# Will this change to a Trainium2 kernel pass its check?

The kernel runs 3 model parts in a row (f5, fnetb, gmlpl) on the 8 cores of one Trainium2 chip. It is written with Tile and Bass and kept as a source tree under src/, which a build step joins into one file. The check builds it, runs it in the instruction-level simulator with the race detector on, and compares the outputs with a reference. The source before the change passes.

## The change

~~~diff
--- a/src/common/exchange.py
+++ b/src/common/exchange.py
@@ -14,15 +14,6 @@
         return buf
     def gather(self, name, in_, pattern, **sizes):
         return self._send(name, [(self.buffers[name][:], in_, pattern)], "repeat", sizes)
-    def gather_packed(self, name, src, n_rows, w, sets, lo=0, width=None):
-        buf, moves = self.buffers[name], []
-        width = width or 128 // n_rows * w
-        for i, s in enumerate(sets):
-            for piece in range(lo // w, -(-(lo + width) // w)):
-                a, b = max(lo, piece * w), min(lo + width, piece * w + w)
-                row = piece * n_rows + 32 * s
-                moves.append((buf[:, 2 * i:2 * i + 2, a - lo:b - lo], src[row:row + 32, a - piece * w:b - piece * w], "R (p q) c -> S (R p) q c"))
-        return self._send(name, moves, "repeat", {"p": 16})
     def gather_rows(self, name, rows, sets=(0,)):
         buf = self.buffers[name]
         moves = [(buf[:, 2 * i:2 * i + 2, :], rows[32 * s:32 * s + 32, :], "R (p q) c -> S (R p) q c") for i, s in enumerate(sets)]
--- a/src/fnetb/config.py
+++ b/src/fnetb/config.py
@@ -31,7 +31,7 @@
                  (f"{_t}_hidT", 1536, _a, _b), (f"{_t}_part", 3072, _a, _b), (f"{_t}_tmp", 768, _a, _b)]
         PLAN += norms.plan(f"ln_b{_s}{_g}", 4, _a, _b)
 for _g in range(2):
-    PLAN += [(f"x1_all{_g}", 3072, "start", "fn1_mix"), (f"y1_g{_g}", 384, "fn1_ffn", "end"), (f"y1_all{_g}", 3072, "fn1_mix", "end")]
+    PLAN += [(f"x1_all{_g}", 3072, "start", "fn1_mix"), (f"y1_g{_g}", 384, "fn1_ffn", "end"), (f"y1_rows{_g}", 1536, "fn1_ffn", "end"), (f"y1_all{_g}", 3072, "fn1_mix", "end")]
 for _w in WEIGHTS:
     PLAN += _w.plan()
 
--- a/src/fnetb/ffn.py
+++ b/src/fnetb/ffn.py
@@ -26,7 +26,10 @@
         out = env.sb(f"y1_g{g}", [128, W])
         norm.apply([(0, out[:])], *args)
         yield out
-        ex.gather_packed(f"y1_all{g}", out, 32, W, (0,))
+        result = env.sb(f"y1_rows{g}", [32, C.D])
+        for c in range(4):
+            nc.scalar.copy(result[:, W * c:W * c + W], out[32 * c:32 * c + 32, :])
+        ex.gather_rows(f"y1_all{g}", result[:])
 def store(env, ex, g):
     env.nc.sync.dma_start(env.outs[1][256 * g:256 * g + 256, :].rearrange("(p q) c -> p q c", q=2), ex[f"y1_all{g}"][:])
 
~~~

## Review

The diff replaces gather_packed by gather_rows in src/fnetb/ffn.py and adds tiles y1_rows0 and y1_rows1 of 1536 bytes to PLAN in src/fnetb/config.py. Where else do gather_packed, gather_rows, y1_all, y1_g and y1_rows occur in src, and does any other caller still need the removed method?

~~~text
$ grep -rnE 'gather_packed|gather_rows|y1_all|y1_g|y1_rows|fn1_ffn|fn1_mix' src
src/gmlpl/config.py:14:    ("wpos", 1024, "f5_out", "gm_mix"), ("wposT", 1024, "fn1_mix", "gm_mix"), ("bpos", 512, "f5_out", "gm_mix"),
src/gmlpl/config.py:16:    ("b_s", 768, "f5_out", "gm_mix"), ("in_tmp", 1024, "fn1_ffn", "gm_in"), ("h_rows", 2048, "fn1_ffn", "gm_in"),
src/gmlpl/config.py:17:    ("h_all", 4096, "fn1_mix", "gm_in"), ("gm_xT", 4096, "gm_in", "gm_in"), ("side", 1536, "gm_in", "gm_mix"),
src/gmlpl/config.py:18:    ("side_st", 64, "gm_in", "gm_mix"), ("side_row", 512, "gm_in", "gm_mix"), ("side_got", 512, "fn1_mix", "gm_mix"),
src/gmlpl/config.py:21:    ("gm_part", 4096, "gm_out", "gm_out"), ("gm_got", 4096, "fn1_mix", "gm_out"), ("y2", 2048, "gm_out", "gm_out"),
src/gmlpl/config.py:22:    ("y2_all", 4096, "fn1_mix", "end"),
src/gmlpl/config.py:23:] + norms.plan("ln_in", 4, "fn1_ffn", "gm_in")
src/gmlpl/leave.py:18:    every = ex.gather_rows("y2_all", y[:], (0,))
src/gmlpl/enter.py:21:    return ex.gather_rows("h_all", h[:])
src/schedule.py:12:          "fn0_mix", "fn0_ffn", "f5_early", "fn1_mix", "fn1_ffn", "fn1_early", "gm_in", "gm_mix", "gm_out", "end"]
src/schedule.py:33:                tail(env, ex, mixing.run(env, 1, *x, ("fn1_mix",)), late, early)
src/schedule.py:35:    env.enter("fn1_ffn")
src/common/exchange.py:17:    def gather_packed(self, name, src, n_rows, w, sets, lo=0, width=None):
src/common/exchange.py:26:    def gather_rows(self, name, rows, sets=(0,)):
src/fnetb/config.py:11:COS_D = Blocks("cd", 6, D, 3, "f5_att", "fn1_mix")
src/fnetb/config.py:12:SIN_D = Blocks("sd", 6, D, 3, "f5_att", "fn1_mix")
src/fnetb/config.py:18:LAST_BUFFERS = {f"{name}{g}": GATHERED for g in (1, 0) for name in ("m1_all", "m1_got", "y1_all")}
src/fnetb/config.py:20:    ("ct_rows", 1024, "f5_out", "f5_ffn"), ("st_rows", 1024, "f5_out", "f5_ffn"), ("ct", 1024, "f5_out", "fn1_mix"),
src/fnetb/config.py:21:    ("x_next", 1536, "fn0_ffn", "fn1_mix"),
src/fnetb/config.py:23:for _s, _m, _end in ((0, "fn0_mix", "f5_early"), (1, "fn1_mix", "gm_mix")):
src/fnetb/config.py:27:        _a, _b = (("fn0_ffn", "f5_early"), ("fn1_ffn", "gm_mix" if _g == 0 else "fn1_ffn"))[_s]
src/fnetb/config.py:28:        _first = "start" if _s == 0 else "fn1_mix"
src/fnetb/config.py:34:    PLAN += [(f"x1_all{_g}", 3072, "start", "fn1_mix"), (f"y1_g{_g}", 384, "fn1_ffn", "end"), (f"y1_all{_g}", 3072, "fn1_mix", "end")]
src/fnetb/ffn.py:7:    every = ex.gather_rows(f"m{sub}_all{g}", x1[32 * g:32 * g + 32, :])
src/fnetb/ffn.py:24:        yield ex.gather_rows(f"x1_all{g}", rows)
src/fnetb/ffn.py:26:        out = env.sb(f"y1_g{g}", [128, W])
src/fnetb/ffn.py:29:        ex.gather_packed(f"y1_all{g}", out, 32, W, (0,))
src/fnetb/ffn.py:31:    env.nc.sync.dma_start(env.outs[1][256 * g:256 * g + 256, :].rearrange("(p q) c -> p q c", q=2), ex[f"y1_all{g}"][:])
src/f5/config.py:49:    ("y_late_all", 6144, "start", "f5_early"), ("y_late_end", 2048, "fn1_mix", "gm_in"), ("y_early_all", 4096, "fn1_mix", "gm_in"),
src/f5/layer.py:67:    every = ex.gather_rows("y_late_all", y_late[:, 0:768], (0, 1))
src/f5/layer.py:74:    ex.gather_rows("y_early_all", y_early[:], (0,))
src/f5/layer.py:75:    ex.gather_rows("y_late_end", y_late[:, 768:1024], (0, 1))
~~~

In src the printed lines show gather_packed called at src/fnetb/ffn.py:29 and defined at src/common/exchange.py:17, with no other caller. Following the definition: what does _send wait for, on which queue does it copy the source, and how do gather_rows and gather_packed map rows and columns into the buffer?

~~~text
$ cat -n src/common/exchange.py | sed -n '1,60p'
1	from contextlib import contextmanager
2	from src.common.cores import ALL
3	class Round:
4	    def __init__(self, env, cc, buffers):
5	        self.env, self.cc, self.buffers = env, cc, buffers
6	        self.sems = dict(zip(buffers, cc.sems))
7	    def __getitem__(self, name):
8	        return self.buffers[name]
9	    def _send(self, name, transfers, how, sizes):
10	        buf = self.buffers[name]
11	        inc = sum(self.cc.remote_dma_broadcast_einops(out, in_, remote_sem=self.sems[name], sizes=sizes or None, **{how: pattern})
12	                  for out, in_, pattern in transfers)
13	        self.cc.wait_inc(self.sems[name], inc, acquire=[buf[:]])
14	        return buf
15	    def gather(self, name, in_, pattern, **sizes):
16	        return self._send(name, [(self.buffers[name][:], in_, pattern)], "repeat", sizes)
17	    def gather_packed(self, name, src, n_rows, w, sets, lo=0, width=None):
18	        buf, moves = self.buffers[name], []
19	        width = width or 128 // n_rows * w
20	        for i, s in enumerate(sets):
21	            for piece in range(lo // w, -(-(lo + width) // w)):
22	                a, b = max(lo, piece * w), min(lo + width, piece * w + w)
23	                row = piece * n_rows + 32 * s
24	                moves.append((buf[:, 2 * i:2 * i + 2, a - lo:b - lo], src[row:row + 32, a - piece * w:b - piece * w], "R (p q) c -> S (R p) q c"))
25	        return self._send(name, moves, "repeat", {"p": 16})
26	    def gather_rows(self, name, rows, sets=(0,)):
27	        buf = self.buffers[name]
28	        moves = [(buf[:, 2 * i:2 * i + 2, :], rows[32 * s:32 * s + 32, :], "R (p q) c -> S (R p) q c") for i, s in enumerate(sets)]
29	        return self._send(name, moves, "repeat", {"p": 16})
30	    def scatter(self, name, in_):
31	        buf = self.buffers[name]
32	        flat = "p a b -> p (a b)"
33	        return self._send(name, [(buf[:].rearrange(flat), in_.rearrange(flat), "R (S p) f -> S (R p) f")], "rearrange", {})
34	@contextmanager
35	def round_of(env, shapes):
36	    buffers = {name: env.sb(name, *spec) for name, spec in shapes.items()}
37	    with env.tc.collective(replica_groups=ALL, shared_outs=[b[:] for b in buffers.values()], sems=len(buffers)) as cc:
38	        yield Round(env, cc, buffers)
~~~

The earlier grep placed the changed call at src/fnetb/ffn.py:29, and the diff shows it behind the yield that follows y1_g. Continuing from that hunk: what shapes do W, the norm and the earlier gather have, and what does the generator around the yields hand to its caller?

~~~text
$ cat -n src/fnetb/ffn.py | sed -n '1,35p'
1	from src.common import norms, packed, split
2	from src.fnetb import config as C
3	W = C.D // 4
4	def run(env, ex, sub, g, x1, banks, in_steps=False, keep_warm=0):
5	    nc, w = env.nc, env.w
6	    tag = f"fn{sub}{g}"
7	    every = ex.gather_rows(f"m{sub}_all{g}", x1[32 * g:32 * g + 32, :])
8	    yield
9	    block = split.block_in_steps if in_steps else split.block
10	    part = yield from block(env, tag, every, w[f"wup{sub}"], w[f"bup{sub}"], w[f"wdown{sub}"], C.D, banks[0:4])
11	    got = ex.scatter(f"m{sub}_got{g}", part[:])
12	    yield
13	    ps = env.ps(f"{tag}_down", banks[4])
14	    own = lambda c: packed.row_picks(env.consts.ident, x1, range(32 * g, 32 * g + 32), W * c, W)
15	    split.fold(env, ps, got, C.D, w[f"bdown{sub}"], own)
16	    norm = norms.Norm(env, f"ln_b{sub}{g}", 4, C.EPS, banks[1], keep_warm)
17	    norm.measure(ps[:, 0:W])
18	    norm.root()
19	    affine, tmp = w[f"aff{sub}"], env.fp(f"{tag}_tmp", [128, W])
20	    args = ps[:, 0:W], affine["gb"][:], affine["bb"][:], tmp[:]
21	    if sub == 0:
22	        rows = env.x_next[32 * g:32 * g + 32, :]
23	        norm.apply(norms.rows_of(rows, 4, W), *args)
24	        yield ex.gather_rows(f"x1_all{g}", rows)
25	    else:
26	        out = env.sb(f"y1_g{g}", [128, W])
27	        norm.apply([(0, out[:])], *args)
28	        yield out
29	        ex.gather_packed(f"y1_all{g}", out, 32, W, (0,))
30	def store(env, ex, g):
31	    env.nc.sync.dma_start(env.outs[1][256 * g:256 * g + 256, :].rearrange("(p q) c -> p q c", q=2), ex[f"y1_all{g}"][:])
~~~

The earlier grep showed fn1_ffn in src/schedule.py at lines 12 and 35. Following env.enter there: in what order do the stages run, when are the y1 generators resumed, and when are they stored?

~~~text
$ cat -n src/schedule.py | sed -n '1,62p'
1	from src.common import consts
2	from src.common.arena import Arena
3	from src.common.env import Env
4	from src.common.exchange import round_of
5	from src.common.order import run as run_to_end
6	from src.common.stream import Stream
7	from src.common.warm import warm
8	from src.f5 import config as f5_config, layer as f5
9	from src.fnetb import config as fnetb_config, layer as fnetb, mixing
10	from src.gmlpl import config as gmlpl_config, layer as gmlpl, tables as gmlpl_tables
11	STAGES = ["start", "x0", "x1", "f5_mod", "f5_front", "f5_qkv", "f5_att", "f5_out", "f5_norm", "f5_ffn",
12	          "fn0_mix", "fn0_ffn", "f5_early", "fn1_mix", "fn1_ffn", "fn1_early", "gm_in", "gm_mix", "gm_out", "end"]
13	LIMIT = 212800
14	def run(tc, ins, outs):
15	    plan = consts.PLAN + f5_config.PLAN + fnetb_config.PLAN + gmlpl_config.PLAN
16	    with tc.sbuf_pool(name="sbuf", bufs=1) as sbuf, tc.psum_pool(name="psum", bufs=1) as psum:
17	        env = Env(tc, ins, outs, Arena(sbuf, psum, plan, STAGES, LIMIT))
18	        env.stream = Stream(env)
19	        biases = {**f5.BIASES, **fnetb.BIASES, **gmlpl.BIASES}
20	        rows = [("f5_mod", name, lambda env, n=name: env.stream.row(n, env.ins[biases[n]])) for name in biases]
21	        late = [("f5_out", "late consts", lambda env: env.consts.late(env))]
22	        env.loads = f5.HEAD + rows + f5.LOADS + late + fnetb.LOADS + gmlpl.LOADS
23	        with tc.manual_schedule():
24	            with round_of(env, {**f5_config.BUFFERS, **fnetb_config.FIRST_BUFFERS}) as ex:
25	                env.consts = consts.Consts(env, lambda: env.enter("start"))
26	                env.enter("x0")
27	                env.enter("x1")
28	                every, late, early = f5.run(env, ex)
29	                fillers = (lambda: (f5.store_late(env, every), warm(env, 8)), lambda: env.enter("f5_early"))
30	                x = fnetb.first(env, ex, lambda s: every[:, s, :], [every], late, fillers)
31	                early = run_to_end(early)
32	            with round_of(env, {**f5_config.REST_BUFFERS, **fnetb_config.LAST_BUFFERS, **gmlpl_config.BUFFERS}) as ex:
33	                tail(env, ex, mixing.run(env, 1, *x, ("fn1_mix",)), late, early)
34	def tail(env, ex, x1, late, early):
35	    env.enter("fn1_ffn")
36	    hot, cold = fnetb.last(env, ex, 1, x1, (0, 1, 2, 3, 4)), fnetb.last(env, ex, 0, x1, (5, 6, 0, 1, 5))
37	    next(hot)
38	    next(cold)
39	    env.w["pos"] = gmlpl_tables.token_weights(env, *env.w["gm_pos"])
40	    warm(env, 12)
41	    next(hot)
42	    next(cold)
43	    y1 = next(hot)
44	    gm = gmlpl.run(env, ex, y1)
45	    next(gm)
46	    next(cold)
47	    f5.send_rest(ex, late, early)
48	    next(gm)
49	    next(hot, None)
50	    next(gm)
51	    f5.store_rest(env, ex)
52	    next(gm)
53	    next(cold)
54	    next(cold, None)
55	    for g in (1, 0):
56	        fnetb.store_set(env, ex, g)
57	    next(gm, None)
~~~

The exchange lines showed one transfer per entry of sets in gather_rows, so one with the default sets, and wait_inc acquiring the buffer; ffn.py shows out has 128 partitions; tail resumes hot at schedule.py:49 and cold at 54. Following Arena from schedule.py:17: how does src/common/arena.py place PLAN tiles, decide lifetimes by stage, and refuse an overflow of LIMIT?

~~~text
$ cat -n src/common/arena.py | sed -n '1,60p'
1	import random
2	from concourse import mybir
3	ALIGN = 32
4	BANK = 2048
5	def fit(plan, stages, order):
6	    placed, out = [], {}
7	    for i in order:
8	        name, size, first, last = plan[i]
9	        a, b = stages.index(first), stages.index(last)
10	        size, at = -(-size // ALIGN) * ALIGN, 0
11	        for lo, hi, x, y in sorted(placed):
12	            if x <= b and a <= y and lo < at + size and at < hi:
13	                at = hi
14	        placed.append((at, at + size, a, b))
15	        out[name] = at
16	    return out, max(hi for _, hi, _, _ in placed)
17	def solve(plan, stages, limit):
18	    assert len({e[0] for e in plan}) == len(plan), "two entries share a name"
19	    assert all(stages.index(a) <= stages.index(b) for _, _, a, b in plan), "an entry ends before it starts"
20	    for seed in range(200):
21	        rnd = random.Random(seed)
22	        weight = [e[1] * (1 + (0.5 * rnd.random() if seed else 0)) for e in plan]
23	        out, end = fit(plan, stages, sorted(range(len(plan)), key=lambda i: -weight[i]))
24	        if end <= limit:
25	            return out
26	    raise AssertionError(f"no fit within {limit}; bytes per stage: {peaks(plan, stages)}")
27	def peaks(plan, stages):
28	    return {s: sum(size for _, size, a, b in plan if stages.index(a) <= i <= stages.index(b)) for i, s in enumerate(stages)}
29	class Arena:
30	    def __init__(self, sbuf, psum, plan, stages, limit):
31	        self.sbuf, self.psum = sbuf, psum
32	        self.offsets = solve(plan, stages, limit)
33	        self.sizes = {name: size for name, size, _, _ in plan}
34	    def tile(self, name, shape, dtype):
35	        words = 1
36	        for n in shape[1:]:
37	            words *= n
38	        size = words * mybir.dt.size(dtype)
39	        assert size <= self.sizes[name], f"{name}: {size} bytes, {self.sizes[name]} planned"
40	        return self.sbuf.tile(shape, dtype, name=name, offset=self.offsets[name])
41	    def bank(self, name, first, shape=(128, 512), dtype=mybir.dt.float32):
42	        return self.psum.tile(list(shape), dtype, name=name, offset=first * BANK)
~~~

The lines showed that solve orders the entries by falling size for seed 0 and by size times a random factor between 1 and 1.5 for later seeds, that fit avoids only entries whose planned stages overlap, and that solve tries up to 200 seeds against 212800 before it raises. Following those entry sizes and stages: which literal PLAN entries does src print, in order to see what is live from fn1_ffn to end beside the two y1_rows?

~~~text
$ grep -rnE '", *[0-9]+, *("|_)|PLAN *\+?= |plan\(|Blocks\(|Rows\(' src
src/gmlpl/config.py:8:WSIDE = Blocks("wside", 8, MINE, 8, "f5_out", "gm_in")
src/gmlpl/config.py:9:WGATE = Blocks("wgate", 8, MINE, 8, "f5_out", "gm_in")
src/gmlpl/config.py:10:WOUT = Blocks("wout", 3, D, 3, "f5_norm", "gm_out")
src/gmlpl/config.py:13:PLAN = [
src/gmlpl/config.py:14:    ("wpos", 1024, "f5_out", "gm_mix"), ("wposT", 1024, "fn1_mix", "gm_mix"), ("bpos", 512, "f5_out", "gm_mix"),
src/gmlpl/config.py:15:    ("g_in", 512, "f5_out", "gm_in"), ("b_in", 512, "f5_out", "gm_in"), ("g_s", 768, "f5_out", "gm_mix"),
src/gmlpl/config.py:16:    ("b_s", 768, "f5_out", "gm_mix"), ("in_tmp", 1024, "fn1_ffn", "gm_in"), ("h_rows", 2048, "fn1_ffn", "gm_in"),
src/gmlpl/config.py:17:    ("h_all", 4096, "fn1_mix", "gm_in"), ("gm_xT", 4096, "gm_in", "gm_in"), ("side", 1536, "gm_in", "gm_mix"),
src/gmlpl/config.py:18:    ("side_st", 64, "gm_in", "gm_mix"), ("side_row", 512, "gm_in", "gm_mix"), ("side_got", 512, "fn1_mix", "gm_mix"),
src/gmlpl/config.py:19:    ("side_ev", 384, "gm_in", "gm_mix"), ("side_mv", 32, "gm_in", "gm_mix"), ("side_rs", 32, "gm_in", "gm_mix"), ("side_tmp", 1536, "gm_mix", "gm_mix"),
src/gmlpl/config.py:20:    ("side_n", 1536, "gm_mix", "gm_mix"), ("gateT", 1536, "gm_in", "gm_mix"), ("zT", 1536, "gm_mix", "gm_out"),
src/gmlpl/config.py:21:    ("gm_part", 4096, "gm_out", "gm_out"), ("gm_got", 4096, "fn1_mix", "gm_out"), ("y2", 2048, "gm_out", "gm_out"),
src/gmlpl/config.py:22:    ("y2_all", 4096, "fn1_mix", "end"),
src/gmlpl/config.py:23:] + norms.plan("ln_in", 4, "fn1_ffn", "gm_in")
src/gmlpl/config.py:25:    PLAN += _w.plan()
src/common/stream.py:51:    def plan(self):
src/common/consts.py:6:PLAN = [
src/common/consts.py:7:    ("picks", 4 * WIDTH, "start", "end"), ("ident", 256, "start", "end"), ("ones", 1024, "start", "end"),
src/common/consts.py:8:    ("ones_f", 64, "start", "end"), ("zeros", 1024, "start", "end"), ("minus_half", 32, "start", "end"),
src/common/consts.py:9:    ("fold_f", 256, "f5_out", "f5_ffn"), ("fold", 128, "f5_out", "end"), *((name, size, "start", "end") for name, size in BIAS_BYTES.items()),
src/common/ffn.py:81:def plan(tag, width, hidden, first, last):
src/common/norms.py:32:def plan(tag, groups, first, last):
src/fnetb/config.py:11:COS_D = Blocks("cd", 6, D, 3, "f5_att", "fn1_mix")
src/fnetb/config.py:12:SIN_D = Blocks("sd", 6, D, 3, "f5_att", "fn1_mix")
src/fnetb/config.py:13:WUP = [Blocks(f"wup{s}", 6, MINE, 6, ("f5_out", "f5_norm")[s], ("f5_early", "gm_mix")[s]) for s in range(2)]
src/fnetb/config.py:14:WDOWN = [Blocks(f"wdown{s}", 3, D, 3, ("f5_out", "f5_norm")[s], ("f5_early", "gm_mix")[s]) for s in range(2)]
src/fnetb/config.py:19:PLAN = [
src/fnetb/config.py:20:    ("ct_rows", 1024, "f5_out", "f5_ffn"), ("st_rows", 1024, "f5_out", "f5_ffn"), ("ct", 1024, "f5_out", "fn1_mix"),
src/fnetb/config.py:21:    ("x_next", 1536, "fn0_ffn", "fn1_mix"),
src/fnetb/config.py:24:    PLAN += [(f"uT{_s}", 1536, _m, _m), (f"fn_tmp{_s}", 1536, _m, _m), (f"m_rows{_s}", 1536, _m, _end)] + norms.plan(f"ln_a{_s}", G, _m, _m)
src/fnetb/config.py:25:    PLAN += [(f"{_k}_a{_s}", 768, "f5_out", _m) for _k in "gb"] + [(f"{_k}_b{_s}", 384, "f5_out", _end) for _k in "gb"]
src/fnetb/config.py:30:        PLAN += [(f"m{_s}_all{_g}", 3072, _first, _b), (f"m{_s}_got{_g}", 3072, _first, _b), (f"{_t}_xT", 3072, _a, _b),
src/fnetb/config.py:31:                 (f"{_t}_hidT", 1536, _a, _b), (f"{_t}_part", 3072, _a, _b), (f"{_t}_tmp", 768, _a, _b)]
src/fnetb/config.py:32:        PLAN += norms.plan(f"ln_b{_s}{_g}", 4, _a, _b)
src/fnetb/config.py:34:    PLAN += [(f"x1_all{_g}", 3072, "start", "fn1_mix"), (f"y1_g{_g}", 384, "fn1_ffn", "end"), (f"y1_all{_g}", 3072, "fn1_mix", "end")]
src/fnetb/config.py:36:    PLAN += _w.plan()
src/f5/config.py:20:WMOD = Blocks("wmod", 8, 768, 2, "x1", "f5_front")
src/f5/config.py:21:X = Blocks("x", 6, D, 1, ["start", "start", "x0", "x0", "x0", "x0"], "f5_qkv")
src/f5/config.py:22:WO = Blocks("wo", 8, D, 4, "f5_mod", "f5_out")
src/f5/config.py:23:WUP = Blocks("wup", 8, HID, 1, "f5_mod", "f5_early")
(66 lines in all)
~~~

The entries printed show that y1_rows0 and y1_rows1 at 1536 bytes from fn1_ffn to end overlap in stages with the entries kept to gm_in, gm_mix or end; f5 was cut off by the line limit. Continuing in src/f5/config.py from those lines: which f5 entries reach past fn1_mix, and how large are the early ones that set the peak?

~~~text
$ cat -n src/f5/config.py | sed -n '5,64p'
5	T, D, HID, HEADS, DH = 768, 1024, 2048, 2, 64
6	EPS = 1e-6
7	SHARDS = {
8	    "f5_w_mod": (None, EIGHT), "f5_b_mod": (EIGHT,),
9	    "f5_w_q": (None, EIGHT), "f5_w_k": (None, EIGHT), "f5_w_v": (None, EIGHT),
10	    "f5_b_q": (EIGHT,), "f5_b_k": (EIGHT,), "f5_b_v": (EIGHT,),
11	}
12	class Group:
13	    def __init__(self, name, first, n_sets):
14	        self.name, self.first, self.n_sets = name, first, n_sets
15	        self.slots = 2 * n_sets
16	        self.rows = 32 * n_sets
17	        self.G = 128 // self.rows
18	        self.W = D // self.G
19	LATE, EARLY = Group("late", 1, 2), Group("early", 0, 1)
20	WMOD = Blocks("wmod", 8, 768, 2, "x1", "f5_front")
21	X = Blocks("x", 6, D, 1, ["start", "start", "x0", "x0", "x0", "x0"], "f5_qkv")
22	WO = Blocks("wo", 8, D, 4, "f5_mod", "f5_out")
23	WUP = Blocks("wup", 8, HID, 1, "f5_mod", "f5_early")
24	WDOWN = Blocks("wdown", 16, D, 4, "f5_front", "f5_early")
25	WEIGHTS = [WMOD, X, WO, WUP, WDOWN]
26	BUFFERS = {"mod_rows": ([16, 384], F32), "got_late": ([128, 4, 128], BF), "got_early": ([128, 2, 128], BF),
27	           "y_late_all": ([128, 4, 768], BF)}
28	REST_BUFFERS = {"y_early_all": ([128, 2, 1024], BF), "y_late_end": ([128, 4, 256], BF)}
29	PLAN = [
30	    ("condr", 256, "start", "f5_front"), ("cond_t", 512, "start", "f5_front"),
31	    ("cond_s", 512, "start", "f5_front"), ("cond_c", 32, "start", "f5_front"), ("bmod", 1536, "start", "f5_front"),
32	    ("mod_mine", 1536, "start", "f5_front"), ("mod_rows", 1536, "start", "f5_att"), ("mod_cols", 192, "f5_qkv", "f5_early"),
33	    ("mod_scale", 32, "f5_qkv", "f5_early"), ("mod_hl", 768, "f5_att", "f5_att"), ("mod_pick", 32, "f5_att", "f5_att"),
34	    ("mod1", 32, "f5_qkv", "f5_qkv"), ("mod0", 32, "f5_qkv", "f5_qkv"),
35	    ("xhat0", 2048, "f5_mod", "f5_qkv"), ("xhat1", 2048, "f5_mod", "f5_qkv"), ("x_st0", 64, "f5_mod", "f5_qkv"),
36	    ("x_st1", 64, "f5_mod", "f5_qkv"), ("x_mv0", 32, "f5_mod", "f5_qkv"), ("x_mv1", 32, "f5_mod", "f5_qkv"),
37	    ("xT", 12288, "f5_mod", "f5_att"),
38	    ("wqkv", 6144, "start", "f5_qkv"), ("wqkv_m", 6144, "f5_front", "f5_att"), ("bqkv", 768, "start", "f5_qkv"),
39	    ("c_row", 1024, "f5_qkv", "f5_qkv"), ("c_col", 32, "f5_qkv", "f5_qkv"), ("c_v", 256, "f5_qkv", "f5_att"),
40	    ("cs", 768, "start", "f5_qkv"), ("csT", 1536, "f5_qkv", "f5_qkv"), ("rope", 768, "f5_qkv", "f5_qkv"),
41	    ("rope_f", 1536, "start", "f5_qkv"), ("cosT", 1536, "f5_qkv", "f5_qkv"), ("sinT", 1536, "f5_qkv", "f5_qkv"),
42	    ("q_b", 1536, "f5_qkv", "f5_qkv"), ("k_b", 1536, "f5_qkv", "f5_qkv"),
43	    ("rope_c0", 768, "f5_qkv", "f5_qkv"), ("rope_c1", 768, "f5_qkv", "f5_qkv"),
44	    ("rope_s0", 768, "f5_qkv", "f5_qkv"), ("rope_s1", 768, "f5_qkv", "f5_qkv"),
45	    ("q_a0", 1536, "x1", "f5_att"), ("q_a1", 1536, "x1", "f5_att"),
46	    ("k_a0", 1536, "x1", "f5_att"), ("k_a1", 1536, "x1", "f5_att"),
47	    ("v_a", 1568, "x1", "f5_att"), ("neg_m", 32, "f5_att", "f5_att"),
48	    ("p0", 9216, "f5_att", "f5_att"), ("p1", 9216, "f5_att", "f5_att"), ("rec", 64, "f5_att", "f5_att"),
49	    ("y_late_all", 6144, "start", "f5_early"), ("y_late_end", 2048, "fn1_mix", "gm_in"), ("y_early_all", 4096, "fn1_mix", "gm_in"),
50	]
51	for _g, _b in ((LATE, "f5_ffn"), (EARLY, "f5_early")):
52	    _n, _w = _g.name, _g.W
53	    PLAN += [(f"gate_a_{_n}", 4 * _w, "f5_att", _b), (f"gate_f_{_n}", 4 * _w, "f5_att", _b), (f"x_{_n}", 2 * _w, "f5_front", _b),
54	             (f"mix_{_n}", 256 * _g.slots, "f5_att", "f5_out"), (f"got_{_n}", 256 * _g.slots, "start", "f5_out"),
55	             (f"mixT_{_n}", 16 * _g.rows, "f5_out", "f5_out"), (f"tmp_{_n}", 4 * _w, "f5_out", _b),
56	             (f"x1_{_n}", 4 * _w, "f5_out", _b), (f"h_{_n}", 2 * _w, "f5_out", _b),
57	             (f"y_{_n}", 2048, "f5_ffn", "gm_in")]
58	    PLAN += norms.plan(f"ln_{_n}", _g.G, "f5_out", _b) + ffn.plan(_n, _w, 2 * _w, "f5_out", _b)
59	for _w in WEIGHTS:
60	    PLAN += _w.plan()
~~~

The f5 lines showed y_late, y_early, y_late_end and y_early_all planned to gm_in, the other printed f5 entries to f5_early or sooner. From the scalar copies in the diff: which src lines copy between 32-row partition groups on scalar, and how do env.sb, env.enter, rows_of and the cold and hot generators define dtype and timing?

~~~text
$ grep -rnE 'scalar\.(copy|activation)|def (sb|ps|fp|enter|rows_of|apply|row_picks|store_set|last|store_rest|send_rest|run)\b|self\.arena|env\.enter\(|^ *yield|GATHERED =|MINE =|32 \* c' src
src/gmlpl/config.py:5:T, D, WIDE, MINE = 256, 1024, 3072, 384
src/gmlpl/layer.py:9:def run(env, ex, y1):
src/gmlpl/layer.py:14:    yield
src/gmlpl/layer.py:15:    env.enter("gm_in")
src/gmlpl/layer.py:19:    yield
src/gmlpl/layer.py:24:    yield
src/gmlpl/layer.py:25:    env.enter("gm_mix")
src/gmlpl/layer.py:28:    yield
src/gmlpl/tables.py:28:    nc.scalar.copy(wT[:], ps[:].rearrange("p s q t -> p s (q t)"))
src/gmlpl/leave.py:16:        take = env.nc.scalar.copy if g // 2 else env.nc.vector.tensor_copy
src/gmlpl/enter.py:8:def run(env, ex, y1, g_in, b_in):
src/gmlpl/spatial.py:20:            b.free[i] = s.mark("act", nc.scalar.activation(side[:, q, :], ps[:, 0:C.MINE], ACT.Gelu_apprx_tanh))
src/gmlpl/spatial.py:30:def run(env, side, got, gateT, wposT, bpos, g_s, b_s):
src/schedule.py:14:def run(tc, ins, outs):
src/schedule.py:25:                env.consts = consts.Consts(env, lambda: env.enter("start"))
src/schedule.py:26:                env.enter("x0")
src/schedule.py:27:                env.enter("x1")
src/schedule.py:29:                fillers = (lambda: (f5.store_late(env, every), warm(env, 8)), lambda: env.enter("f5_early"))
src/schedule.py:35:    env.enter("fn1_ffn")
src/common/section.py:49:    def last(self, engine):
src/common/split.py:28:            copy = self.nc.scalar.copy if engine == "act" else self.nc.vector.tensor_copy
src/common/split.py:41:            self.free[i] = s.mark("act", self.nc.scalar.activation(out[:, c, :], ps[:, 0:T], ACT.Gelu_apprx_tanh))
src/common/split.py:54:                copy = self.nc.scalar.copy if n else self.nc.vector.tensor_copy
src/common/split.py:62:    yield
src/common/split.py:75:    yield
src/common/order.py:1:def run(stage):
src/common/packed.py:25:def row_picks(ident, src, rows, lo, width):
src/common/consts.py:42:        env.nc.scalar.copy(self.ident[:], self.ident_f)
src/common/env.py:6:        self.tc, self.nc, self.ins, self.outs, self.arena = tc, tc.nc, ins, outs, arena
src/common/env.py:10:    def enter(self, stage):
src/common/env.py:14:    def sb(self, name, shape, dtype=BF):
src/common/env.py:15:        return self.arena.tile(name, shape, dtype)
src/common/env.py:16:    def fp(self, name, shape):
src/common/env.py:17:        return self.arena.tile(name, shape, F32)
src/common/env.py:18:    def ps(self, name, bank, shape=(128, 512), dtype=F32):
src/common/env.py:19:        return self.arena.bank(name, bank, shape, dtype)
src/common/ffn.py:30:            copy = self.nc.scalar.copy if engine == "act" else self.nc.vector.tensor_copy
src/common/ffn.py:42:        return s.mark("act", self.nc.scalar.activation(self.hid[:, at:at + size], self.up_ps[c][:, 0:size], ACT.Gelu_apprx_tanh))
src/common/ffn.py:63:    def run(self, x, wup, bup, n_up, wdown, bdown, n_down, extra=None, take=None, uses=(), warm=0):
src/common/ffn.py:77:        yield
(94 lines in all)
~~~

The _send lines in exchange.py pass in_ and a semaphore to remote_dma_broadcast_einops and then call wait_inc with acquire of the buffer. Following those two names into the libraries: where are they defined, and which lines there say how the source read and the destination write are ordered?

~~~text
$ grep -rnE 'def (remote_dma_broadcast_einops|remote_dma_broadcast|wait_inc|collective)\b|remote_sem|shared_outs' lib/concourse
(library or docs, not printed)
~~~

The src list was cut at 40 of 94 lines; it shows env.sb defaulting to BF, gm_in entered after gmlpl layer's first yield and gm_mix after its third. The library list pointed to bass.py:811 and integration.py:7088, without saying how reads are ordered. Which library or tile lines define acquire for wait_inc and track in_ of the broadcast?

~~~text
$ grep -rnE 'acquire: |acquire=|def wait_inc|def remote_dma_broadcast_einops|class TileCollective|def manual_schedule|def _?release_(shared|outs)' lib/concourse
(library or docs, not printed)
~~~

The hunk's copies move 32-partition groups of out onto partitions 0 to 31 at column offsets; ffn.py:23 passes rows_of to norm.apply for the same packing, and the truncated list did not show norms. In src/common/norms.py: which engine writes out, does it also cross partition groups, and how is the column order of rows_of defined?

~~~text
$ cat -n src/common/norms.py | sed -n '1,75p'
1	from src.common.env import ALU, F32
2	from src.common.warm import warm
3	class Norm:
4	    def __init__(self, env, tag, groups, eps, bank, keep_warm=0):
5	        self.env, self.nc, self.tag, self.G, self.eps, self.bank, self.keep_warm = env, env.nc, tag, groups, eps, bank, keep_warm
6	    def measure(self, src):
7	        nc, k = self.nc, self.env.consts
8	        own = self.env.fp(f"{self.tag}_st", [128, 1, 6])
9	        nc.vector.bn_stats(own[:, 0, :], src)
10	        apart = self.env.fp(f"{self.tag}_ap", [128, self.G, 6])
11	        nc.vector.tensor_tensor(apart[:], k.apart[self.G], own[:].to_broadcast([128, self.G, 6]), ALU.mult)
12	        self.ps = self.env.ps(f"{self.tag}_ps", self.bank, (128, 6 * self.G))
13	        self.landed = nc.tensor.matmul(self.ps[:], k.same_row[self.G], apart[:].rearrange("p g s -> p (g s)"), start=True, stop=True)
14	        warm(self.env, self.keep_warm)
15	    def root(self):
16	        self.mv = self.env.fp(f"{self.tag}_mv", [128, 2])
17	        self.nc.vector.bn_aggr(self.mv[:], self.ps[:])
18	        rstd(self.env, self.mv[:, 1:2], self.mv[:, 1:2], self.eps)
19	    def center(self, out, src):
20	        self.nc.vector.tensor_scalar(out, src, self.mv[:, 0:1], self.mv[:, 1:2], ALU.subtract, ALU.mult)
21	    def apply(self, outs, src, gain, bias, tmp):
22	        self.nc.vector.scalar_tensor_tensor(tmp, src, self.mv[:, 0:1], gain, ALU.subtract, ALU.mult)
23	        for lo, out in outs:
24	            hi = lo + out.shape[0]
25	            self.nc.vector.scalar_tensor_tensor(out, tmp[lo:hi], self.mv[lo:hi, 1:2], bias[lo:hi], ALU.mult, ALU.add)
26	def rstd(env, out, var, eps):
27	    env.nc.vector.tensor_scalar(out, var, eps, None, ALU.add)
28	    env.nc.gpsimd.tensor_tensor(out, out, env.consts.minus_half[:, 0:out.shape[1]], ALU.pow)
29	def rows_of(tile, groups, width):
30	    n = 128 // groups
31	    return [(n * g, tile[:, width * g:width * g + width]) for g in range(groups)]
32	def plan(tag, groups, first, last):
33	    return [(f"{tag}_st", 32, first, last), (f"{tag}_ap", 24 * groups, first, last), (f"{tag}_mv", 32, first, last)]
~~~

norms.py lines 21 to 31 showed vector writing the packed groups at offset width times g, across partition groups, matching the hunk's columns. The library list pointed to lib/concourse/tile.py lines 603 to 800. There: how are the source read, buffer overwrite, and wait count of a broadcast ordered, and what does entering the collective wait for?

~~~text
$ cat -n lib/concourse/tile.py | sed -n '612,690p'
(library or docs, not printed)
~~~

The tile.py lines answered part of the question: without local_sem, Tile itself gives a send a completion semaphore, and data arrival is declared by wait_inc with acquire. Entry to the collective was covered only in part. The exchange lines pass no local_sem. Placement against 212800 and the contents of fnetb.last were not worked through. Does the check confirm that the changed kernel passes?

## Verdict

1. Change: four moves per y1_all buffer become one. Scalar copies fill y1_rows, which gather_rows sends. 2. Values: the removed lines 21-24 of exchange.py put source rows 32*piece at columns piece*W; the copies put rows 32*c at columns W*c. norms.py:29-31 uses the same packing, and the 32-row pattern with p=16 is unchanged. 3. Count: inc is summed from the sends actually made and waited on that name's own semaphore (exchange.py:6, 11-13), so fewer moves shrink both sides together. 4. Source read: vector writes out (norms.py:25), scalar copies it into y1_rows, then the send reads y1_rows. _send passes no local_sem, so by tile.py Tile gives the send a completion semaphore; ordering of the copies before the send is likely Tile's tracking of tiles. 5. Memory: y1_rows is planned at 1536 bytes, 768 columns of two bytes, from fn1_ffn to end. It is first taken at schedule.py:49 and 54, after fn1_ffn is entered at line 35. arena.py:12 lets it share bytes with entries ending before fn1_ffn, such as x_next and x1_all; their last uses in mixing were not read. 6. Open: whether one of 200 seeds still fits 212800 (arena.py:20-26), whether a moved layout exposes a wrong lifetime, and scalar queue order around lines 49 and 54. The fit weighs most, since every offset may move. The literal f5 entries printed above 4096 bytes end by f5_early, so a fit is likely, and the kernel likely passes.

Forecast: passes.

## The check

~~~text
tile_stack_f5_fnetb_gmlpl.py: 34 modules, 1532 lines
Relative error of output 0 in the simulator: 2.514e-03
Relative error of output 1 in the simulator: 4.624e-03
Relative error of output 2 in the simulator: 6.047e-03
1 passed
~~~

## What the pass rests on

The check passed with the relative errors of the three outputs between 2.5e-03 and 6.1e-03, which answers that the changed kernel passes, though not why. The four scalar copies into y1_rows standing before gather_rows are one candidate guard. Where do the libraries raise the messages on uninitialized or conflicting bytes, and for which reads?

~~~text
$ grep -rnE 'potentially conflicting with|uninitialized (read|mem|data|sbuf)|[Uu]ninitialized|def (check|_check)_(read|uninit|init)' lib/concourse
(library or docs, not printed)
~~~

The class text in lib/concourse/tile.py said that Tile gives a send without local_sem a completion semaphore, and the method list of that file named wait_inc at line 727. For the candidate order of copies before send: which lines in tile.py speak of tiles read before they are written or of reads of unwritten tiles?

~~~text
$ grep -rnE '[Uu]nwritten|before (it is|being|any) writ|never written|read.before.writ|uninit|no writer|without (a )?writ' lib/concourse/tile.py
(nothing)
~~~

The two greps did not show where the messages are raised; the second matched no line of tile.py. The first one pointed to ring_allgather_16_cores_pipelined.py line 715, on never-written SBUF and the simulator's check. Does that passage say whether a transfer that sends from unwritten SBUF trips the check?

~~~text
$ cat -n lib/concourse/kernels/custom_comms/ring_allgather_16_cores_pipelined.py | sed -n '704,726p'
(library or docs, not printed)
~~~

The same greps matched no line in tile.py, while wait_inc stands at line 727 there. The copy order hangs on how Tile treats the broadcast's source. What does the docstring of wait_inc say of accesses to a source or a buffer after a send?

~~~text
$ cat -n lib/concourse/tile.py | sed -n '727,800p'
(library or docs, not printed)
~~~

The docstring of wait_inc answered for the buffer: later accesses to acquire wait for arrivals, but nothing in it fills the source of a send. The comment in the ring file says of one copy there that the simulator's check would reject it for reading SBUF that was not written, and is silent on sends. If the fourth copy into y1_rows follows the send, does the check stop the run, or do wrong columns reach output 1?

The safety of the new single send rests on all four scalar copies standing ahead of gather_rows, since the send reads all 32 rows of 768 columns in result at once. The order guards columns 3*W to 4*W, which only the copy for c = 3 writes. The patch keeps three copies ahead and traces the fourth after the send. The send then has no write of those columns to wait for, and the late copy likely waits for its read. The send should take bytes that y1_rows has not written, left by another tensor or by nothing.

~~~diff
--- a/src/fnetb/ffn.py
+++ b/src/fnetb/ffn.py
@@ -27,9 +27,10 @@
         norm.apply([(0, out[:])], *args)
         yield out
         result = env.sb(f"y1_rows{g}", [32, C.D])
-        for c in range(4):
+        for c in range(3):
             nc.scalar.copy(result[:, W * c:W * c + W], out[32 * c:32 * c + 32, :])
         ex.gather_rows(f"y1_all{g}", result[:])
+        nc.scalar.copy(result[:, W * 3:W * 4], out[96:128, :])
 def store(env, ex, g):
     env.nc.sync.dma_start(env.outs[1][256 * g:256 * g + 256, :].rearrange("(p q) c -> p q c", q=2), ex[f"y1_all{g}"][:])
 
~~~

Bad read: the build likely succeeds, and the run stops at the broadcast for y1_all1, with a message that the bytes read in y1_rows1 are uninitialized or potentially conflicting with another tensor.

~~~text
tile_stack_f5_fnetb_gmlpl.py: 34 modules, 1533 lines
E   concourse.bass_interp.WorkerFailure: Worker process crashed during simulation: 1 (exit code 1), 2 (exit code 1), 3 (exit code 1), 4 (exit code 1), 5 (exit code 1), 6 (exit code 1), 7 (exit code 1)
E   Worker 1 raised RuntimeError: Attempt to read data for sbuf tensor y1_rows1_2413 (id: 226) accessed memory that's potentially conflicting with
E     - y_late_all_112 (debug: Some(OpDebugInfo(OpDebugInfoData { op_name: None, tensorizer_id: None, filename: Some("tile_stack_f5_fnetb_gmlpl.py"), lineno: Some(43), bass_funcname: Some("common_arena__Arena.tile"), kernel_name: Some("test_tile_stack_f5_fnetb_gmlpl:timed_kernel"), 
E    [len(self.mem_ids) = 241]
E   caused by RuntimeError: in instruction I-2417: OpDebugInfo(OpDebugInfoData { op_name: None, tensorizer_id: None, filename: Some("tile_stack_f5_fnetb_gmlpl.py"), lineno: Some(89), bass_funcname: Some("common_exchange__Round._send.<locals>.<genexpr>"), kernel_name: Some("test_tile_stack_f5_fnetb_gmlpl:timed_kernel"), 
E   (The other workers' errors are in this exception's `raised`, and on stderr.)
1 failed
~~~

## Why

In src/fnetb/ffn.py, four scalar copies fill the column quarters of y1_rows before gather_rows sends its 32 rows in one transfer, in the column order of the four old moves. That run passed. With only the fourth copy moved behind the send, worker 1 stopped in _send: the read of y1_rows1 met bytes potentially conflicting with y_late_all, a tile planned to end at f5_early, before y1_rows begins at fn1_ffn. This bears out the order of copies and send. The runs do not isolate the summed count in src/common/exchange.py, its acquire of y1_all, or the planned end of y1_rows.

In both versions that passed, the writes to the y1 tile being sent stood before its send; the version that failed had one quarter's write after it.

Read before the verdict: src/common/exchange.py:1-60, src/fnetb/ffn.py:1-35, src/schedule.py:1-62, src/common/arena.py:1-60, src/f5/config.py:5-64, src/common/norms.py:1-75, lib/concourse/tile.py:612-690.
